# Will this change to a Trainium2 kernel pass its check?

The kernel runs 3 model parts in a row (whispe, codegen350, persimmon) on the 8 cores of one Trainium2 chip. It is written with Tile and Bass and kept as a source tree under src/, which a build step joins into one file. The check builds it, runs it in the instruction-level simulator with the race detector on, and compares the outputs with a reference. The source before the change passes.

## The change

~~~diff
--- a/src/codegen350/attention.py
+++ b/src/codegen350/attention.py
@@ -1,18 +1,18 @@
 from src.common.arena import Banks, Ring
 from src.common.env import F32, P
-from src.common.softmax import Pipeline, Unit, divide
+from src.common.softmax import Pipeline, Unit
 from src.codegen350 import config as C
 def attention(env, st, pool, b):
-    a = env.arena
-    pipe = Pipeline(env, pool, C.SCALE, Banks(a, (0, 1), "c_s"), Banks(a, (2,), "c_t"), *(Ring(a, [f"c.{n}{i}" for i in range(2)]) for n in ("p", "pt")))
+    a, nc = env.arena, env.nc
+    rings = (Ring(a, [f"c.{n}{i}" for i in range(2)]) for n in ("p", "pt"))
+    pipe = Pipeline(env, pool, Banks(a, (0, 1), "c_s"), Banks(a, (2,), "c_t"), *rings, ("act", "dve"))
+    both = a.bank(3, [P, 2, P], F32, "c_m")
     units = []
     for qt in (2 * b + 1, 2 * b):
-        both = a.bank(3, [P, 2, 2, P], F32, f"c_m{qt}") if qt % 2 else both
-        out = (both[:, qt % 2, 0, :], both[:, qt % 2, 1, :])
         for h in range(C.HEADS_HERE):
-            units.append(Unit(st.q, st.k, st.v, h, C.HEAD_DIM, qt, (qt + 1) * P, True, out))
+            units.append(Unit(st.q, st.k, st.v, h, C.HEAD_DIM, qt, (qt + 1) * P, True, lambda qt=qt: both[:, qt % 2, :]))
     def after(u):
         if u.e.start:
-            divide(env, pool, st.mix[:, u.qt * P : (u.qt + 1) * P], *u.out)
+            nc.vector.tensor_copy(st.mix[:, u.qt * P : (u.qt + 1) * P], u.out())
     return pipe.run(units, after)
 
--- a/src/codegen350/mlp.py
+++ b/src/codegen350/mlp.py
@@ -6,7 +6,7 @@
     return slice(b * C.SPAN, (b + 1) * C.SPAN)
 def up(env, st, b):
     def gelu(t, ps):
-        env.nc.scalar.activation(st.hid[:, t, _cols(b)], ps, ACT.Gelu_apprx_tanh, bias=st.cols.col("b_up", t))
+        env.nc.scalar.activation(st.hid[:, t, _cols(b)], ps, ACT.Gelu_apprx_tanh, bias=st.bias[:, 3 + t : 4 + t])
     return hidden(env, Banks(env.arena, (0, 1), "c_up"), st.w_up, lambda kt: env.exchange.inbox.h[b][:, :, kt, :], C.HT, gelu)
 class Down:
     def __init__(self, env, st, b, part):
--- a/src/codegen350/norm_in.py
+++ b/src/codegen350/norm_in.py
@@ -3,7 +3,7 @@
 from src.codegen350 import config as C
 def norm_in(env, st, pool, y0, b, sums):
     x = y0[:, :, b * C.BLOCK : (b + 1) * C.BLOCK]
-    norm_columns(env, pool, sums, st.h_own[:, b, :, :], x, x, C.EPS, st.cols.col("g_a"), st.cols.col("b_a"))
+    norm_columns(env, pool, sums, st.h_own[:, b, :, :], x, x, C.EPS)
     env.exchange.gather(env.exchange.inbox.h[b][:].rearrange("p r k i -> p r (k i)"), st.h_own[:, b, :, :].rearrange("p k i -> p (k i)"))
-    env.nc.vector.tensor_tensor(st.resid[:, b, :, :], x, st.cols.col("b_down").unsqueeze(2).broadcast_to([P, C.KT, C.BLOCK]), op=ALU.add)
+    env.nc.gpsimd.tensor_tensor(st.resid[:, b, :, :], x, st.cols.col("b_down").unsqueeze(2).broadcast_to([P, C.KT, C.BLOCK]), op=ALU.add)
 
--- a/src/codegen350/qkv.py
+++ b/src/codegen350/qkv.py
@@ -1,17 +1,18 @@
 from src.common.arena import Banks
-from src.common.env import ALU, BF16, F32, P
+from src.common.env import ACT, ALU, BF16, F32, P
 from src.codegen350 import config as C
 class Project:
     def __init__(self, env, st, pool):
         self.env, self.st, self.pool = env, st, pool
         self.banks = Banks(env.arena, (0, 1), "c_qkv")
-    def flat(self, w, b):
-        nc = self.env.nc
+    def flat(self, n, b):
+        nc, st = self.env.nc, self.st
+        w = (st.w_k, st.w_q, st.w_v)[n]
         ps = self.banks.take([P, C.SPAN], F32)
         for kt in range(C.KT):
             nc.tensor.matmul(ps[:], w[:, kt, :], self.env.exchange.inbox.h[b][:, :, kt, :], start=kt == 0, stop=kt == C.KT - 1)
         flat = self.pool.tile([P, C.SPAN], BF16, name="flat", bufs=3)
-        nc.scalar.copy(flat[:], ps[:])
+        nc.scalar.activation(flat[:], ps[:], ACT.Identity, bias=st.bias[:, n : n + 1], scale=C.SCALE if n == 1 else 1.0)
         return flat
     def rotate(self, name, flat, b):
         nc, st = self.env.nc, self.st
@@ -29,10 +30,10 @@
             nc.tensor.transpose(turned[:, j, :], flat[:, j * P : (j + 1) * P], self.env.consts.ident[:])
         nc.vector.tensor_copy(st.v[:, 2 * b : 2 * b + 2, :], turned[:])
     def run(self, b):
-        k = self.flat(self.st.w_k, b)
-        q = self.flat(self.st.w_q, b)
+        k = self.flat(0, b)
+        q = self.flat(1, b)
         self.rotate("k", k, b)
-        v = self.flat(self.st.w_v, b)
+        v = self.flat(2, b)
         self.rotate("q", q, b)
         self.turn_values(v, b)
 
--- a/src/codegen350/setup.py
+++ b/src/codegen350/setup.py
@@ -1,5 +1,6 @@
 from src.common.consts import make_pair_swap
-from src.common.env import BF16, F32, P, RANKS
+from src.common.env import ALU, BF16, F32, P
+from src.common.fold import fold_bias, fold_gain
 from src.common.vectors import load_rows, turn_rows
 from src.codegen350 import config as C
 class State:
@@ -15,7 +16,7 @@
     for n in ("cos", "sin"):
         st.tables[n] = const.tile([P, C.TT, C.ROTATED // 2], BF16, name=f"{n}_rows")
         sec.add(st.tables[n], st.tables[n][:], w(n).rearrange("(t p) j -> p t j", p=P))
-    sec.issue()
+    sec.issue(depth=4)
     return st
 def turn(env, st, const, pool):
     nc = env.nc
@@ -34,6 +35,17 @@
         nc.vector.tensor_copy(table[:], turned[:].rearrange("p t q -> p (t q)"))
         setattr(st, name, table)
     st.swap = make_pair_swap(env, const, env.consts.ident, C.HEADS_HERE, C.HEAD_DIM, C.ROTATED)
+def fold(env, st, const):
+    ps = env.arena.bank(7, [P, 3 + C.HT], F32, "fold")
+    for n, name in enumerate(("w_k", "w_q", "w_v")):
+        fold_bias(env, ps[:, n : n + 1], getattr(st, name), st.cols.exact("b_a"))
+    fold_bias(env, ps[:, 3:], st.w_up, st.cols.exact("b_a"))
+    st.bias = const.tile([P, 3 + C.HT], F32, name="c_bias")
+    env.nc.vector.tensor_copy(st.bias[:, :3], ps[:, :3])
+    env.nc.vector.tensor_scalar(st.bias[:, 1:2], ps[:, 1:2], C.SCALE, None, op0=ALU.mult)
+    env.nc.vector.tensor_tensor(st.bias[:, 3:], ps[:, 3:], st.cols.col("b_up"), op=ALU.add)
+    for name in ("w_k", "w_q", "w_v", "w_up"):
+        yield from fold_gain(env, getattr(st, name), st.cols.col("g_a"))
 def place(env, st):
     a = env.arena
     st.h_own = a.place("c.h_own", [P, C.BLOCKS, C.KT, C.BLOCK], BF16)
--- a/src/common/arena.py
+++ b/src/common/arena.py
@@ -13,7 +13,7 @@
 _W2 = _row(_end(_W1), ("c.w_k", 2048), ("c.w_q", 2048), ("c.w_v", 2048), ("c.w_o", 2048), ("c.w_up", 8192), ("c.w_down", 8192))
 _W3 = _row(_end(_W2), ("p.w_up", 32768), ("p.w_down", 32768))
 _HID = _row(0, *[(f"w.hid{b}", 2048) for b in BLOCKS])
-_P_ACT = _row(_W1["w.w_o"][0], ("p.h", 8192), ("p.hid", 4096), ("p.resid", 2048), ("p.xn_own", 512), ("p.twice", 1024))
+_P_ACT = _row(_W1["w.w_o"][0], ("p.hid", 4096), ("p.resid", 2048), ("p.xn_own", 512), ("p.twice", 1024))
 _IN = _row(_end(_W3), *[(f"in.mix{b}", 512) for b in BLOCKS], *[(f"in.h{b}", 4096) for b in BLOCKS], *[(f"in.parts{b}", 4096) for b in BLOCKS], ("in.cols", 1024))
 _FRONT = _row(_end(_IN), *[(f"w.x{t}", 2048) for t in range(6)], ("w.q", 1536), ("w.k", 1536), ("w.v", 1536), ("w.h", 12288))
 _SOFT = _row(_end(_IN), *[(f"w.p{i}", 1536) for i in BLOCKS], *[(f"w.pt{i}", 1536) for i in BLOCKS])
--- /dev/null
+++ b/src/common/fold.py
@@ -0,0 +1,18 @@
+from src.common.env import ALU, P
+def fold_bias(env, ps, w, bias):
+    k_tiles = w.shape[1]
+    for t in range(w.shape[2] // P):
+        for kt in range(k_tiles):
+            env.nc.tensor.matmul(ps[:, t : t + 1], w[:, kt, t * P : (t + 1) * P], bias[:, kt : kt + 1], start=kt == 0, stop=kt == k_tiles - 1)
+def fold_gain(env, w, gain):
+    for kt in range(w.shape[1]):
+        env.nc.gpsimd.tensor_scalar(w[:, kt, :], w[:, kt, :], gain[:, kt : kt + 1], 1.0, op0=ALU.mult, op1=ALU.mult)
+        yield
+def fold_twice(env, w, gain):
+    half = w.shape[1] // 2
+    for kt in range(half):
+        low, high = w[:, kt, :], w[:, kt + half, :]
+        env.nc.scalar.mul(high, high, gain[:, kt + half : kt + half + 1])
+        env.nc.vector.scalar_tensor_tensor(low, low, gain[:, kt : kt + 1], high, op0=ALU.mult, op1=ALU.add)
+        yield
+
--- a/src/common/norms.py
+++ b/src/common/norms.py
@@ -14,7 +14,7 @@
         env.nc.scalar.activation(out, turned, ACT.Identity, bias=bias, scale=gain)
     else:
         env.nc.vector.tensor_scalar(out, turned, gain, bias, op0=ALU.mult, op1=ALU.add)
-def norm_columns(env, pool, sums, out, x, x_bf16, eps, gain=None, bias=None):
+def norm_columns(env, pool, sums, out, x, x_bf16, eps):
     nc = env.nc
     _, tiles, n = x.shape
     dim = tiles * P
@@ -24,14 +24,9 @@
     c = pool.tile(wide, F32, name="lc_c")
     nc.vector.scalar_tensor_tensor(c[:], sums[:, 0, :].unsqueeze(1).broadcast_to(wide), -1.0 / dim, x, op0=ALU.mult, op1=ALU.add)
     sq = pool.tile(wide, BF16, name="lc_sq")
-    nc.vector.tensor_tensor(sq[:], c[:], c[:], op=ALU.mult)
+    nc.scalar.activation(sq[:], c[:], ACT.Square)
     for t in range(tiles):
         nc.tensor.matmul(sums[:, 1, :], env.consts.ones[:], sq[:, t, :], start=t == 0, stop=t == tiles - 1)
-    if gain is not None:
-        nc.vector.tensor_tensor(c[:], c[:], gain.unsqueeze(2).broadcast_to(wide), op=ALU.mult)
     h = rsqrt(env, pool, sums[:, 1, :], 1.0 / dim, eps)
-    scaled = c[:] if bias is not None else out
-    nc.vector.scalar_tensor_tensor(scaled, c[:], -2.0, h[:].unsqueeze(1).broadcast_to(wide), op0=ALU.mult, op1=ALU.mult)
-    if bias is not None:
-        nc.vector.tensor_tensor(out, c[:], bias.unsqueeze(2).broadcast_to(wide), op=ALU.add)
+    nc.vector.scalar_tensor_tensor(out, c[:], -2.0, h[:].unsqueeze(1).broadcast_to(wide), op0=ALU.mult, op1=ALU.mult)
 
--- a/src/common/softmax.py
+++ b/src/common/softmax.py
@@ -6,9 +6,9 @@
         self.e = slice(head * head_dim, (head + 1) * head_dim)
         self.tiles = keys // P
 class Pipeline:
-    def __init__(self, env, pool, scale, scores, turns, p, pt):
-        self.env, self.pool, self.scale = env, pool, scale
-        self.scores, self.turns, self.p, self.pt = scores, turns, p, pt
+    def __init__(self, env, pool, scores, turns, p, pt, copies):
+        self.env, self.pool = env, pool
+        self.scores, self.turns, self.p, self.pt, self.copies, self.n = scores, turns, p, pt, copies, 0
     def score(self, u):
         nc, c = self.env.nc, self.env.consts
         u.s = self.scores.take([P, u.keys], F32)
@@ -20,24 +20,29 @@
             nc.tensor.matmul(u.s[:, u.keys - P :], c.ident[:], c.mask[:], start=False, stop=True, skip_group_check=True)
     def exp(self, u):
         nc = self.env.nc
-        top, shift = (self.pool.tile([P, 1], F32, name=f"sm_{n}", bufs=3) for n in ("max", "shift"))
-        nc.vector.reduce_max(top[:], u.s[:], axis=AXIS.X)
-        nc.vector.tensor_scalar(shift[:], top[:], -self.scale, None, op0=ALU.mult)
+        low, total, inv = (self.pool.tile([P, 1], F32, name=f"sm_{n}", bufs=3) for n in ("low", "sum", "inv"))
+        nc.vector.reduce_max(low[:], u.s[:], axis=AXIS.X, negate=True)
         u.p = self.p.take([P, u.keys], BF16)
-        nc.scalar.activation(u.p[:], u.s[:], ACT.Exp, bias=shift[:], scale=self.scale)
+        nc.scalar.activation(u.p[:], u.s[:], ACT.Exp, bias=low[:], accum_out=total[:])
+        u.total, u.inv = total, inv
+    def divide(self, u):
+        nc = self.env.nc
+        nc.vector.reciprocal(u.inv[:], u.total[:])
+        nc.gpsimd.tensor_scalar(u.p[:], u.p[:], u.inv[:], 1.0, op0=ALU.mult, op1=ALU.mult)
     def turn(self, u):
         nc = self.env.nc
         turned = self.turns.take([P, u.tiles, P], BF16)
         for rt in range(u.tiles):
             nc.tensor.transpose(turned[:, rt, :], u.p[:, rt * P : (rt + 1) * P], self.env.consts.ident[:])
         u.pt = self.pt.take([P, u.tiles, P], BF16)
-        nc.scalar.copy(u.pt[:], turned[:])
+        self.n += 1
+        if self.copies[self.n % len(self.copies)] == "act":
+            nc.scalar.copy(u.pt[:], turned[:])
+        else:
+            nc.vector.tensor_copy(u.pt[:], turned[:])
     def mix(self, u):
-        nc, (mixed, sums) = self.env.nc, u.out
         for rt in range(u.tiles):
-            nc.tensor.matmul(mixed[u.e, :], u.v[:, rt, u.e], u.pt[:, rt, :], start=rt == 0, stop=rt == u.tiles - 1)
-        for rt in range(u.tiles):
-            nc.tensor.matmul(sums[u.e, :], self.env.consts.ones[:, : u.e.stop - u.e.start], u.pt[:, rt, :], start=rt == 0, stop=rt == u.tiles - 1)
+            self.env.nc.tensor.matmul(u.out()[u.e, :], u.v[:, rt, u.e], u.pt[:, rt, :], start=rt == 0, stop=rt == u.tiles - 1)
     def run(self, units, after):
         n = len(units)
         for i in range(-2, n + 1):
@@ -45,15 +50,12 @@
                 self.score(units[i + 2])
             if 0 <= i + 1 < n:
                 self.exp(units[i + 1])
+            if 0 <= i < n:
+                self.divide(units[i])
             if 0 <= i - 1:
                 self.mix(units[i - 1])
                 after(units[i - 1])
             if 0 <= i < n:
                 self.turn(units[i])
             yield i
-def divide(env, pool, out, mixed, sums):
-    inv = pool.tile([P, P], F32, name="sm_inv")
-    env.nc.vector.reciprocal(inv[:], sums)
-    shape = lambda ap: ap.rearrange("p (s i) -> p s i", s=out.shape[1]) if len(out.shape) == 3 else ap
-    env.nc.vector.tensor_tensor(out, shape(mixed), shape(inv[:]), op=ALU.mult)
 
--- a/src/common/stream.py
+++ b/src/common/stream.py
@@ -5,6 +5,9 @@
         self.env = env
         self.ring = [env.tc.alloc_semaphore(f"stream{i}") for i in range(RING)]
         self.used = 0
+    def take(self, n):
+        self.used += n
+        return [self.ring[i % RING] for i in range(self.used - n, self.used)]
     def section(self, name):
         return Section(self, name)
     def place(self, name, dram):
@@ -23,14 +26,28 @@
         step = tile.shape[1] // pieces
         self.group(tile, [(tile[:, i * step : (i + 1) * step, :], src[:, i * step : (i + 1) * step, :]) for i in range(pieces)], queue)
         return tile
-    def issue(self):
-        s = self.stream
-        done = {}
+    def issue(self, depth=None):
+        s, done = self.stream, {}
         with s.env.tc.tile_critical(name=f"stream_{self.name}", done=done):
+            if depth:
+                self._paced(s.take(depth), done)
+                return
             for tile, pairs, queue in self.jobs:
-                sem = s.ring[s.used % RING]
-                s.used += 1
+                (sem,) = s.take(1)
                 for out, src in pairs:
                     queue.dma_start(out, src).then_inc(sem, 16)
                 done[(sem, 16 * len(pairs))] = [tile]
+    def _paced(self, sems, done):
+        n, depth = 0, len(sems)
+        for tile, pairs, queue in self.jobs:
+            last = {}
+            for out, src in pairs:
+                sem, turn = sems[n % depth], n // depth
+                if turn:
+                    queue.wait_ge(sem, 16 * turn)
+                queue.dma_start(out, src).then_inc(sem, 16)
+                last[n % depth] = 16 * (turn + 1)
+                n += 1
+            for k, value in last.items():
+                done.setdefault((sems[k], value), []).append(tile)
 
--- a/src/common/vectors.py
+++ b/src/common/vectors.py
@@ -1,10 +1,13 @@
 from src.common.env import BF16, F32, P
 class Columns:
-    def __init__(self, tile, spans):
-        self.tile, self.spans = tile, spans
+    def __init__(self, tile, exact, spans):
+        self.tile, self.bf16, self.spans = tile, exact, spans
     def col(self, name, t=None):
         a, b = self.spans[name]
         return self.tile[:, a:b] if t is None else self.tile[:, a + t : a + t + 1]
+    def exact(self, name):
+        a, b = self.spans[name]
+        return self.bf16[:, a:b]
 def load_rows(pool, section, vectors, name, queue):
     spans, at = {}, 0
     for key, ap in vectors.items():
@@ -18,11 +21,17 @@
 def turn_rows(env, pool, bank, rows, spans, name):
     at = rows.shape[0]
     env.nc.tensor.transpose(bank[:, :at], rows[:], env.consts.ident[:at, :at])
-    tile = pool.tile([P, at], F32, name=f"{name}_cols")
+    tile, exact = (pool.tile([P, at], d, name=f"{name}_cols{d.name}") for d in (F32, BF16))
     env.nc.vector.tensor_copy(tile[:], bank[:, :at])
-    return Columns(tile, spans)
-def load_broadcast(pool, section, ap, rows, name, queue):
-    tile = pool.tile([rows, ap.shape[0]], BF16, name=name)
-    section.add(tile, tile[:], ap.rearrange("(o n) -> o n", o=1).broadcast_to([rows, ap.shape[0]]), queue)
+    env.nc.vector.tensor_copy(exact[:], bank[:, :at])
+    return Columns(tile, exact, spans)
+def load_row(pool, section, ap, name, queue):
+    tile = pool.tile([1, ap.shape[0]], BF16, name=name)
+    section.add(tile, tile[:], ap.rearrange("(o n) -> o n", o=1), queue)
+    return tile
+def spread_row(env, pool, ps, row, name):
+    env.nc.tensor.matmul(ps, env.consts.ones[:1, :], row[:], start=True, stop=True)
+    tile = pool.tile([P, row.shape[1]], F32, name=name)
+    env.nc.vector.tensor_copy(tile[:], ps)
     return tile
 
--- a/src/persimmon/mlp.py
+++ b/src/persimmon/mlp.py
@@ -6,9 +6,9 @@
     ring = Ring(env.arena, ("p.pos0", "p.pos1"))
     def square_relu(t, ps):
         pos = ring.take([P, C.TOKENS], F32)
-        env.nc.scalar.activation(pos[:], ps, ACT.Relu, bias=st.cols.col("b_up", t))
+        env.nc.scalar.activation(pos[:], ps, ACT.Relu, bias=st.b_up[:, t : t + 1])
         env.nc.vector.tensor_tensor(st.hid[:, t, :], pos[:], pos[:], op=ALU.mult)
-    return hidden(env, Banks(env.arena, (0, 1, 2, 3), "p_up"), st.w_up, lambda kt: st.h[:, kt, :], C.HT, square_relu)
+    return hidden(env, Banks(env.arena, (0, 1, 2, 3), "p_up"), st.w_up[:, : C.KH, :], lambda kt: env.exchange.inbox.h[2][:, :, kt, :], C.HT, square_relu)
 def down(env, st, tt):
     nc, x = env.nc, env.exchange
     banks = Banks(env.arena, (4, 5, 0, 1), "p_dn")
--- a/src/persimmon/norm_in.py
+++ b/src/persimmon/norm_in.py
@@ -1,12 +1,6 @@
-from src.common.env import ALU
 from src.common.norms import norm_columns
 from src.persimmon import config as C
 def norm_in(env, st, pool, y1, sums):
     norm_columns(env, pool, sums, st.xn_own[:], y1, y1, C.EPS)
     env.exchange.gather(env.exchange.inbox.h[2][:].rearrange("p r k i -> p r (k i)"), st.xn_own[:].rearrange("p k i -> p (k i)"))
-def spread_gains(env, st):
-    for kt in range(C.KT):
-        env.nc.vector.tensor_scalar(st.h[:, kt, :].rearrange("p (r i) -> p r i", i=C.BLOCK), env.exchange.inbox.h[2][:, :, kt % C.KH, :],
-                                    st.cols.col("g_m", kt), st.cols.col("b_m", kt), op0=ALU.mult, op1=ALU.add)
-        yield
 
--- a/src/persimmon/setup.py
+++ b/src/persimmon/setup.py
@@ -1,5 +1,6 @@
-from src.common.env import BF16, F32, P
-from src.common.vectors import load_broadcast, load_rows, turn_rows
+from src.common.env import ALU, BF16, F32, P
+from src.common.fold import fold_bias, fold_twice
+from src.common.vectors import load_row, load_rows, spread_row, turn_rows
 from src.persimmon import config as C
 class State:
     pass
@@ -8,16 +9,23 @@
     w = lambda n: env.ins["persimmon_" + n]
     sec = env.stream.section("persimmon")
     st.rows, st.spans = load_rows(const, sec, {k: w(k) for k in ("g_m", "b_m", "b_up")}, "p", None)
-    st.b_down = load_broadcast(const, sec, w("b_down"), P, "p_b_down", None)
+    st.b_down_row = load_row(const, sec, w("b_down"), "p_b_down_row", None)
     for n in ("w_up", "w_down"):
         setattr(st, n, sec.weight(f"p.{n}", w(n), 8))
-    sec.issue()
+    sec.issue(depth=3)
     return st
 def turn(env, st, const):
     st.cols = turn_rows(env, const, env.arena.bank(7, [P, 128], BF16, "cols"), st.rows, st.spans, "p")
+    st.b_down = spread_row(env, const, env.arena.bank(7, [P, C.COLS], F32, "spread")[:], st.b_down_row, "p_b_down")
+def fold(env, st, const):
+    ps = env.arena.bank(7, [P, C.HT], F32, "fold")
+    fold_bias(env, ps, st.w_up, st.cols.exact("b_m"))
+    st.b_up = const.tile([P, C.HT], F32, name="p_b_up")
+    env.nc.vector.tensor_tensor(st.b_up[:], ps[:], st.cols.col("b_up"), op=ALU.add)
+    yield
+    yield from fold_twice(env, st.w_up, st.cols.col("g_m"))
 def place(env, st):
     a = env.arena
-    st.h = a.place("p.h", [P, C.KT, C.TOKENS], BF16)
     st.hid = a.place("p.hid", [P, C.HT, C.TOKENS], BF16)
     st.resid = a.place("p.resid", [P, C.TT, C.COLS], F32)
     st.xn_own = a.place("p.xn_own", [P, C.KH, C.BLOCK], BF16)
--- a/src/schedule.py
+++ b/src/schedule.py
@@ -29,6 +29,7 @@
         steps(att, 7)
         w_merge.merge(env, w, pool, 1)
         steps(att, 1)
+        drain(w_setup.fold(env, w, const))
         c_setup.turn(env, c, const, pool)
         p_setup.turn(env, p, const)
         steps(att, 3)
@@ -36,6 +37,7 @@
         steps(att, 1)
         drain(att, w_mlp.up(env, w, 1), w_mlp.down(env, w, 1, part(0)))
         w_merge.merge(env, w, pool, 2)
+        drain(c_setup.fold(env, c, const))
         drain(w_mlp.up(env, w, 0))
         c_setup.place(env, c)
         sums = w_mlp.finish(env, w, 1, 6)
@@ -46,7 +48,7 @@
         project = c_qkv.Project(env, c, pool)
         project.run(1)
         drain(c_mlp.up(env, c, 1))
-        drain(w_mlp.down(env, w, 2, part(0)))
+        weave(w_mlp.down(env, w, 2, part(0)), p_setup.fold(env, p, const))
         project.run(0)
         down = [c_mlp.Down(env, c, b, part(b)) for b in (0, 1)]
         weave(c_attention.attention(env, c, pool, 1), down[1].mlp())
@@ -61,7 +63,7 @@
         p_norm.norm_in(env, p, pool, y1, sums)
         p_finish.send_residual(env, p, y1)
         drain(down[0].attention())
-        drain(p_norm.spread_gains(env, p), p_mlp.up(env, p))
+        drain(p_mlp.up(env, p))
         c_mlp.finish(env, c, 0, 6)
         c_mlp.rows_out(env, c, 7)
         p_finish.residual(env, p, 6)
--- a/src/whispe/attention.py
+++ b/src/whispe/attention.py
@@ -1,29 +1,26 @@
 from src.common.arena import Banks, Ring
-from src.common.env import F32, P
-from src.common.softmax import Pipeline, Unit, divide
+from src.common.env import ALU, F32, P
+from src.common.softmax import Pipeline, Unit
 from src.whispe import config as C
 def attention(env, st, pool, blocks):
-    a = env.arena
-    pipe = Pipeline(env, pool, C.SCALE, Banks(a, (0, 2), "w_s"), Banks(a, (4, 5), "w_t"), *(Ring(a, [f"w.{n}{i}" for i in range(3)]) for n in ("p", "pt")))
-    units, mixed = [], {}
+    a, nc = env.arena, env.nc
+    rings = (Ring(a, [f"w.{n}{i}" for i in range(3)]) for n in ("p", "pt"))
+    pipe = Pipeline(env, pool, Banks(a, (0, 2), "w_s"), Banks(a, (4, 5), "w_t"), *rings, ("act", "dve", "act"))
+    units, banks = [], {}
     for b in blocks:
         for qt in (2 * b, 2 * b + 1):
             for h in range(C.HEADS_HERE):
-                units.append(Unit(st.q, st.k, st.v, h, C.HEAD_DIM, qt, C.TOKENS, False, _Late(a, mixed, qt, "w_m")))
+                units.append(Unit(st.q, st.k, st.v, h, C.HEAD_DIM, qt, C.TOKENS, False, lambda qt=qt: mixed(qt)))
+    def mixed(qt):
+        if qt not in banks:
+            banks[qt] = a.bank(6, [P, P], F32, "w_m")
+        return banks[qt]
     def after(u):
-        if u.e.start == 0:
-            return
-        b, first = u.qt // 2, u.qt % 2 * 4
-        divide(env, pool, st.mix[b][:, first : first + 4, :], *u.out)
-        if first:
-            env.exchange.scatter(env.exchange.inbox.mix[b][:], st.mix[b][:].rearrange("p s i -> p (s i)"))
+        if u.e.start:
+            b, first = u.qt // 2, u.qt % 2 * 4
+            out, src = st.mix[b][:, first : first + 4, :], mixed(u.qt)[:].rearrange("p (s i) -> p s i", s=4)
+            nc.vector.tensor_scalar(out, src, st.cols.col("b_v"), None, op0=ALU.add)
+            if first:
+                env.exchange.scatter(env.exchange.inbox.mix[b][:], st.mix[b][:].rearrange("p s i -> p (s i)"))
     return pipe.run(units, after)
-class _Late:
-    def __init__(self, arena, seen, qt, name):
-        self.arena, self.seen, self.qt, self.name = arena, seen, qt, name
-    def __iter__(self):
-        if self.qt not in self.seen:
-            self.seen[self.qt] = self.arena.bank(6, [P, 2, P], F32, self.name)
-        both = self.seen[self.qt]
-        return iter((both[:, 0, :], both[:, 1, :]))
 
--- a/src/whispe/merge.py
+++ b/src/whispe/merge.py
@@ -17,7 +17,7 @@
     near = pool.tile([P, C.KT, C.BLOCK], BF16, name="x1_near")
     nc.vector.tensor_tensor(near[:], y, st.x1[:, :, own], op=ALU.add)
     nc.vector.tensor_tensor(st.x1[:, :, own], y, st.x1[:, :, own], op=ALU.add)
-    norm_columns(env, pool, sums, st.h2_own[b][:], st.x1[:, :, own], near[:], C.EPS, st.cols.col("g_m"), st.cols.col("b_m"))
+    norm_columns(env, pool, sums, st.h2_own[b][:], st.x1[:, :, own], near[:], C.EPS)
     env.exchange.gather(box.h[b][:].rearrange("p r k i -> p r (k i)"), st.h2_own[b][:].rearrange("p k i -> p (k i)"))
-    nc.vector.tensor_tensor(st.x1[:, :, own], st.x1[:, :, own], st.cols.col("b_down").unsqueeze(2).broadcast_to([P, C.KT, C.BLOCK]), op=ALU.add)
+    nc.gpsimd.tensor_tensor(st.x1[:, :, own], st.x1[:, :, own], st.cols.col("b_down").unsqueeze(2).broadcast_to([P, C.KT, C.BLOCK]), op=ALU.add)
 
--- a/src/whispe/mlp.py
+++ b/src/whispe/mlp.py
@@ -4,7 +4,7 @@
 from src.whispe import config as C
 def up(env, st, b, banks=(0, 1)):
     def gelu(t, ps):
-        env.nc.scalar.activation(st.hid[b][:, t, :], ps, ACT.Gelu_apprx_tanh, bias=st.cols.col("b_up", t))
+        env.nc.scalar.activation(st.hid[b][:, t, :], ps, ACT.Gelu_apprx_tanh, bias=st.b_up[:, t : t + 1])
     return hidden(env, Banks(env.arena, banks, "w_up"), st.w_up, lambda kt: env.exchange.inbox.h[b][:, :, kt, :], C.HT, gelu)
 def down(env, st, b, part, banks=(2, 3, 4, 5)):
     terms = [(st.w_down[:, ht, :], st.hid[b][:, ht, :]) for ht in range(C.HT)]
--- a/src/whispe/norm_in.py
+++ b/src/whispe/norm_in.py
@@ -15,8 +15,11 @@
         x = self.st.x[tt]
         row_moments(env, self.pool, self.mv[:, tt, :], x[:])
         rsqrt_pool(env, self.rstd[:, one], self.mv[:, tt, 1:2], C.EPS, env.consts.minus_half[:, :1])
-        nc.vector.scalar_tensor_tensor(self.shift[:, one], self.mv[:, tt, 0:1], -1.0, self.rstd[:, one], op0=ALU.mult, op1=ALU.mult)
-        nc.scalar.activation(x[:], x[:], ACT.Identity, bias=self.shift[:, one], scale=self.rstd[:, one])
+        nc.gpsimd.tensor_scalar(self.shift[:, one], self.mv[:, tt, 0:1], self.rstd[:, one], -1.0, op0=ALU.mult, op1=ALU.mult)
+        if tt % 2:
+            nc.gpsimd.tensor_scalar(x[:], x[:], self.rstd[:, one], self.shift[:, one], op0=ALU.mult, op1=ALU.add)
+        else:
+            nc.scalar.activation(x[:], x[:], ACT.Identity, bias=self.shift[:, one], scale=self.rstd[:, one])
     def turn(self, third):
         env, nc = self.env, self.env.nc
         self.turned = [self.banks.take([P, C.KT // 2, C.SPAN], BF16) for _ in range(2)]
--- a/src/whispe/qkv.py
+++ b/src/whispe/qkv.py
@@ -1,5 +1,5 @@
 from src.common.arena import Banks
-from src.common.env import ACT, ALU, F32, P
+from src.common.env import ACT, F32, P
 from src.whispe import config as C
 class Project:
     def __init__(self, env, st):
@@ -12,7 +12,10 @@
         ps = self.banks.take([P, C.SPAN], F32)
         for kt in range(C.KT):
             env.nc.tensor.matmul(ps[:], w[:, kt, :], st.h[:, kt, cols], start=kt == 0, stop=kt == C.KT - 1)
-        env.nc.scalar.activation(out[:, cols], ps[:], ACT.Identity, bias=st.cols.col("b_" + name))
+        if name == "q":
+            env.nc.scalar.activation(out[:, cols], ps[:], ACT.Identity, bias=st.b_q[:], scale=C.SCALE)
+        else:
+            env.nc.scalar.activation(out[:, cols], ps[:], ACT.Identity, bias=st.cols.col("b_k"))
     def values(self, third):
         env, st = self.env, self.st
         ps = self.banks.take([P, 2, P], F32)
@@ -20,6 +23,5 @@
             tt = 2 * third + j
             for kt in range(C.KT):
                 env.nc.tensor.matmul(ps[:, j, :], st.h[:, kt, tt * P : (tt + 1) * P], st.w_v[:, kt, :], start=kt == 0, stop=kt == C.KT - 1)
-        bias = st.b_v[:].unsqueeze(1).broadcast_to([P, 2, P])
-        env.nc.vector.tensor_tensor(st.v[:, 2 * third : 2 * third + 2, :], ps[:], bias, op=ALU.add)
+        env.nc.vector.tensor_copy(st.v[:, 2 * third : 2 * third + 2, :], ps[:])
 
--- a/src/whispe/setup.py
+++ b/src/whispe/setup.py
@@ -1,6 +1,7 @@
 from concourse import bass
-from src.common.env import BF16, F32, P, RANKS
-from src.common.vectors import load_broadcast, load_rows, turn_rows
+from src.common.env import ALU, BF16, F32, P, RANKS
+from src.common.fold import fold_bias, fold_gain
+from src.common.vectors import load_rows, turn_rows
 from src.whispe import config as C
 class State:
     pass
@@ -15,8 +16,7 @@
     st.g_a, st.b_a = (const.tile([P, C.KT], BF16, name=f"w_{n}") for n in ("g_a", "b_a"))
     for n in ("g_a", "b_a"):
         sec.add(getattr(st, n), getattr(st, n)[:], w(n).rearrange("(p t) -> p t", t=C.KT), nc.scalar)
-    st.b_v = load_broadcast(const, sec, w("b_v"), P, "w_b_v", nc.scalar)
-    st.rows, st.spans = load_rows(const, sec, {k: w(k) for k in ("b_q", "b_k", "g_m", "b_m", "b_up", "b_o", "b_down")}, "w", nc.scalar)
+    st.rows, st.spans = load_rows(const, sec, {k: w(k) for k in ("b_q", "b_k", "b_v", "g_m", "b_m", "b_up", "b_o", "b_down")}, "w", nc.scalar)
     for n in ("w_k", "w_q", "w_v"):
         t = a.place(f"w.{n}", [P, C.KT, P], BF16)
         sec.add(t, t[:], w(n).rearrange("(p t) n -> p t n", t=C.KT))
@@ -39,9 +39,17 @@
     st.y0 = a.place("w.y0", [P, C.KT, C.OWN], BF16)
 def place_hidden(env, st):
     st.hid = [env.arena.place(f"w.hid{b}", [P, C.HT, C.SPAN], BF16) for b in range(C.BLOCKS)]
+def fold(env, st, const):
+    ps = env.arena.bank(7, [P, C.HT], F32, "fold")
+    fold_bias(env, ps, st.w_up, st.cols.exact("b_m"))
+    st.b_up = const.tile([P, C.HT], F32, name="w_b_up")
+    env.nc.vector.tensor_tensor(st.b_up[:], ps[:], st.cols.col("b_up"), op=ALU.add)
+    yield from fold_gain(env, st.w_up, st.cols.col("g_m"))
 def turn(env, st, const):
     st.cols = turn_rows(env, const, env.arena.bank(7, [P, 128], BF16, "cols"), st.rows, st.spans, "w")
     st.gain, st.bias = (const.tile([P, C.KT], F32, name=f"w_{n}_a32") for n in ("g", "b"))
     env.nc.vector.tensor_copy(st.gain[:], st.g_a[:])
     env.nc.vector.tensor_copy(st.bias[:], st.b_a[:])
+    st.b_q = const.tile([P, 1], F32, name="w_b_q")
+    env.nc.vector.tensor_scalar(st.b_q[:], st.cols.col("b_q"), C.SCALE, None, op0=ALU.mult)
 
~~~

## Review

Nothing has been printed yet apart from the change itself. In which order does src/schedule.py issue the three kernels' steps?

~~~text
$ cat -n src/schedule.py | sed -n '1,80p'
1	from src.codegen350 import attention as c_attention
2	from src.codegen350 import mlp as c_mlp
3	from src.codegen350 import norm_in as c_norm
4	from src.codegen350 import qkv as c_qkv
5	from src.codegen350 import setup as c_setup
6	from src.common.env import BF16, P, RANKS
7	from src.common.exchange import Exchange
8	from src.common.mlp import drain, weave
9	from src.common.stream import Stream
10	from src.persimmon import finish as p_finish
11	from src.persimmon import mlp as p_mlp
12	from src.persimmon import norm_in as p_norm
13	from src.persimmon import setup as p_setup
14	from src.whispe import attention as w_attention
15	from src.whispe import merge as w_merge
16	from src.whispe import mlp as w_mlp
17	from src.whispe import norm_in as w_norm
18	from src.whispe import qkv as w_qkv
19	from src.whispe import setup as w_setup
20	def run(env, stack, const, pool):
21	    env.stream = Stream(env)
22	    w, c, p = w_setup.load(env, const), c_setup.load(env, const), p_setup.load(env, const)
23	    env.exchange = Exchange(env, stack, 24)
24	    w_setup.place(env, w)
25	    with env.tc.manual_schedule():
26	        att = whispe_front(env, const, pool, w)
27	        w_setup.place_hidden(env, w)
28	        part = lambda n: env.arena.place(f"part{n % 2}", [P, RANKS, 256], BF16)
29	        steps(att, 7)
30	        w_merge.merge(env, w, pool, 1)
31	        steps(att, 1)
32	        c_setup.turn(env, c, const, pool)
33	        p_setup.turn(env, p, const)
34	        steps(att, 3)
35	        w_merge.merge(env, w, pool, 0)
36	        steps(att, 1)
37	        drain(att, w_mlp.up(env, w, 1), w_mlp.down(env, w, 1, part(0)))
38	        w_merge.merge(env, w, pool, 2)
39	        drain(w_mlp.up(env, w, 0))
40	        c_setup.place(env, c)
41	        sums = w_mlp.finish(env, w, 1, 6)
42	        c_norm.norm_in(env, c, pool, w.y0, 1, sums)
43	        drain(w_mlp.down(env, w, 0, part(1)), w_mlp.up(env, w, 2))
44	        sums = w_mlp.finish(env, w, 0, 7)
45	        c_norm.norm_in(env, c, pool, w.y0, 0, sums)
46	        project = c_qkv.Project(env, c, pool)
47	        project.run(1)
48	        drain(c_mlp.up(env, c, 1))
49	        drain(w_mlp.down(env, w, 2, part(0)))
50	        project.run(0)
51	        down = [c_mlp.Down(env, c, b, part(b)) for b in (0, 1)]
52	        weave(c_attention.attention(env, c, pool, 1), down[1].mlp())
53	        drain(down[1].attention())
54	        w_mlp.finish(env, w, 2, 7)
55	        drain(c_mlp.up(env, c, 0))
56	        weave(c_attention.attention(env, c, pool, 0), down[0].mlp())
57	        w_mlp.rows_out(env, w, 0)
58	        sums = c_mlp.finish(env, c, 1, 1)
59	        p_setup.place(env, p)
60	        y1 = c.y1[:, :, 32:64]
61	        p_norm.norm_in(env, p, pool, y1, sums)
62	        p_finish.send_residual(env, p, y1)
63	        drain(down[0].attention())
64	        drain(p_norm.spread_gains(env, p), p_mlp.up(env, p))
65	        c_mlp.finish(env, c, 0, 6)
66	        c_mlp.rows_out(env, c, 7)
67	        p_finish.residual(env, p, 6)
68	        drain(p_mlp.down(env, p, 0), p_mlp.down(env, p, 1))
69	        p_finish.finish(env, p, 0, 2)
70	        p_finish.finish(env, p, 1, 3)
71	def whispe_front(env, const, pool, w):
72	    norm, project = w_norm.NormIn(env, w, pool), w_qkv.Project(env, w)
73	    for tt in range(2):
74	        norm.moments(tt)
75	    w_setup.turn(env, w, const)
76	    for third in range(3):
77	        norm.turn(third)
78	        norm.affine(third)
79	        for tt in range(2 * third + 2, min(6, 2 * third + 4)):
80	            norm.moments(tt)
~~~

The change edits the plan of src/common/arena.py. Which byte ranges overlap, and how do place, bank and Ring release the earlier tensors?

~~~text
$ cat -n src/common/arena.py | sed -n '1,54p'
1	from concourse import mybir
2	BANK, FLOAT32 = 2048, mybir.dt.float32
3	BLOCKS = range(3)
4	def _row(base, *items):
5	    out = {}
6	    for name, size in items:
7	        out[name] = (base, size)
8	        base += size
9	    return out
10	def _end(row):
11	    return max(a + n for a, n in row.values())
12	_W1 = _row(0, ("w.w_k", 2048), ("w.w_q", 2048), ("w.w_v", 2048), ("w.w_o", 16384), ("w.w_up", 8192), ("w.w_down", 8192))
13	_W2 = _row(_end(_W1), ("c.w_k", 2048), ("c.w_q", 2048), ("c.w_v", 2048), ("c.w_o", 2048), ("c.w_up", 8192), ("c.w_down", 8192))
14	_W3 = _row(_end(_W2), ("p.w_up", 32768), ("p.w_down", 32768))
15	_HID = _row(0, *[(f"w.hid{b}", 2048) for b in BLOCKS])
16	_P_ACT = _row(_W1["w.w_o"][0], ("p.h", 8192), ("p.hid", 4096), ("p.resid", 2048), ("p.xn_own", 512), ("p.twice", 1024))
17	_IN = _row(_end(_W3), *[(f"in.mix{b}", 512) for b in BLOCKS], *[(f"in.h{b}", 4096) for b in BLOCKS], *[(f"in.parts{b}", 4096) for b in BLOCKS], ("in.cols", 1024))
18	_FRONT = _row(_end(_IN), *[(f"w.x{t}", 2048) for t in range(6)], ("w.q", 1536), ("w.k", 1536), ("w.v", 1536), ("w.h", 12288))
19	_SOFT = _row(_end(_IN), *[(f"w.p{i}", 1536) for i in BLOCKS], *[(f"w.pt{i}", 1536) for i in BLOCKS])
20	_C_ACT = _row(_end(_IN), ("c.h_own", 1024), ("c.resid", 2048), ("c.q", 1024), ("c.k", 1024), ("c.v", 1024), ("c.mix", 1024), ("c.hid", 4096),
21	              *[(f"c.p{i}", 1024) for i in range(2)], *[(f"c.pt{i}", 1024) for i in range(2)], ("c.y1", 1024))
22	_PART = _row(_FRONT["w.h"][0], ("part0", 4096), ("part1", 4096), ("w.rows", 2048), ("c.rows", 2048))
23	_BACK = _row(_end(_FRONT), *[(f"w.mix{b}", 512) for b in BLOCKS], ("w.x1", 3072), *[(f"w.h2_own{b}", 512) for b in BLOCKS], ("w.y0", 1536), ("w.own", 2048))
24	_P_BACK = _row(_end(_FRONT), ("p.x_flat", 1024), ("p.y2", 1024), ("p.pos0", 1024), ("p.pos1", 1024))
25	PLAN = {**_W1, **_W2, **_W3, **_HID, **_P_ACT, **_IN, **_FRONT, **_SOFT, **_C_ACT, **_PART, **_BACK, **_P_BACK}
26	class Arena:
27	    def __init__(self, env, stack):
28	        self.sbuf = stack.enter_context(env.tc.tile_pool(name="arena", bufs=1))
29	        self.psum = stack.enter_context(env.tc.psum_pool(name="banks", bufs=1))
30	    def place(self, name, shape, dtype):
31	        at, size = PLAN[name]
32	        n = {"bfloat16": 2, "float32": 4}[dtype.name]
33	        for d in shape[1:]:
34	            n *= d
35	        assert n <= size, (name, n, size)
36	        return self.sbuf.tile(list(shape), dtype, name=name.replace(".", "_"), offset=at)
37	    def bank(self, first, shape, dtype, name):
38	        return self.psum.tile(list(shape), dtype, name=name, tag=f"bank{first}_{name}", offset=first * BANK)
39	    def norm_bank(self, first, name):
40	        both = self.bank(first, [128, 320], FLOAT32, name)
41	        return both[:, :256].rearrange("p (k i) -> p k i", k=8), both[:, 256:].rearrange("p (j i) -> p j i", j=2)
42	class Banks:
43	    def __init__(self, arena, firsts, name):
44	        self.arena, self.firsts, self.name, self.n = arena, firsts, name, 0
45	    def take(self, shape, dtype):
46	        first = self.firsts[self.n % len(self.firsts)]
47	        self.n += 1
48	        return self.arena.bank(first, shape, dtype, self.name)
49	class Ring:
50	    def __init__(self, arena, names):
51	        self.arena, self.names, self.n = arena, names, 0
52	    def take(self, shape, dtype):
53	        self.n += 1
54	        return self.arena.place(self.names[(self.n - 1) % len(self.names)], shape, dtype)
~~~

The change paces sections in src/common/stream.py. How many semaphores are in the ring, and which jobs and queues does a section hold?

~~~text
$ cat -n src/common/stream.py | sed -n '1,35p'
1	from src.common.env import BF16, P
2	RING = 26
3	class Stream:
4	    def __init__(self, env):
5	        self.env = env
6	        self.ring = [env.tc.alloc_semaphore(f"stream{i}") for i in range(RING)]
7	        self.used = 0
8	    def section(self, name):
9	        return Section(self, name)
10	    def place(self, name, dram):
11	        k, n = dram.shape
12	        return self.env.arena.place(name, [P, k // P, n], BF16)
13	class Section:
14	    def __init__(self, stream, name):
15	        self.stream, self.name, self.jobs = stream, name, []
16	    def add(self, tile, out, dram, queue=None):
17	        self.group(tile, [(out, dram)], queue)
18	    def group(self, tile, pairs, queue=None):
19	        self.jobs.append((tile, pairs, queue or self.stream.env.nc.sync))
20	    def weight(self, name, dram, pieces=1, queue=None):
21	        tile = self.stream.place(name, dram)
22	        src = dram.rearrange("(t p) n -> p t n", p=P)
23	        step = tile.shape[1] // pieces
24	        self.group(tile, [(tile[:, i * step : (i + 1) * step, :], src[:, i * step : (i + 1) * step, :]) for i in range(pieces)], queue)
25	        return tile
26	    def issue(self):
27	        s = self.stream
28	        done = {}
29	        with s.env.tc.tile_critical(name=f"stream_{self.name}", done=done):
30	            for tile, pairs, queue in self.jobs:
31	                sem = s.ring[s.used % RING]
32	                s.used += 1
33	                for out, src in pairs:
34	                    queue.dma_start(out, src).then_inc(sem, 16)
35	                done[(sem, 16 * len(pairs))] = [tile]
~~~

src/common/stream.py showed a ring of 26 semaphores, one per job, with the sync queue as default; the file did not name the jobs. How many jobs does the whispe section hold, and on which queues?

~~~text
$ cat -n src/whispe/setup.py | sed -n '1,46p'
1	from concourse import bass
2	from src.common.env import BF16, F32, P, RANKS
3	from src.common.vectors import load_broadcast, load_rows, turn_rows
4	from src.whispe import config as C
5	class State:
6	    pass
7	def load(env, const):
8	    nc, a = env.nc, env.arena
9	    st = State()
10	    w = lambda n: env.ins["whispe_" + n]
11	    sec = env.stream.section("whispe")
12	    st.x = [a.place(f"w.x{tt}", [P, C.DIM], BF16) for tt in range(C.TT)]
13	    for tt in range(C.TT):
14	        sec.add(st.x[tt], st.x[tt][:], w("x")[tt * P : (tt + 1) * P, :])
15	    st.g_a, st.b_a = (const.tile([P, C.KT], BF16, name=f"w_{n}") for n in ("g_a", "b_a"))
16	    for n in ("g_a", "b_a"):
17	        sec.add(getattr(st, n), getattr(st, n)[:], w(n).rearrange("(p t) -> p t", t=C.KT), nc.scalar)
18	    st.b_v = load_broadcast(const, sec, w("b_v"), P, "w_b_v", nc.scalar)
19	    st.rows, st.spans = load_rows(const, sec, {k: w(k) for k in ("b_q", "b_k", "g_m", "b_m", "b_up", "b_o", "b_down")}, "w", nc.scalar)
20	    for n in ("w_k", "w_q", "w_v"):
21	        t = a.place(f"w.{n}", [P, C.KT, P], BF16)
22	        sec.add(t, t[:], w(n).rearrange("(p t) n -> p t n", t=C.KT))
23	        setattr(st, n, t)
24	    st.own = a.place("w.own", [C.OWN, C.DIM], BF16)
25	    own = [bass.ds(env.rank * C.BLOCK + b * C.BLOCK * RANKS, C.BLOCK) for b in range(C.BLOCKS)]
26	    sec.group(st.own, [(st.own[b * C.BLOCK : (b + 1) * C.BLOCK, :], w("x")[own[b], :]) for b in range(C.BLOCKS)])
27	    for n, pieces in (("w_o", 4), ("w_up", 2), ("w_down", 2)):
28	        setattr(st, n, sec.weight(f"w.{n}", w(n), pieces))
29	    sec.issue()
30	    return st
31	def place(env, st):
32	    a, blocks = env.arena, range(C.BLOCKS)
33	    st.h = a.place("w.h", [P, C.KT, C.TOKENS], BF16)
34	    st.q, st.k = (a.place(f"w.{n}", [P, C.TOKENS], BF16) for n in "qk")
35	    st.v = a.place("w.v", [P, C.TT, P], BF16)
36	    st.mix = [a.place(f"w.mix{b}", [P, RANKS, C.BLOCK], BF16) for b in blocks]
37	    st.x1 = a.place("w.x1", [P, C.KT, C.OWN], F32)
38	    st.h2_own = [a.place(f"w.h2_own{b}", [P, C.KT, C.BLOCK], BF16) for b in blocks]
39	    st.y0 = a.place("w.y0", [P, C.KT, C.OWN], BF16)
40	def place_hidden(env, st):
41	    st.hid = [env.arena.place(f"w.hid{b}", [P, C.HT, C.SPAN], BF16) for b in range(C.BLOCKS)]
42	def turn(env, st, const):
43	    st.cols = turn_rows(env, const, env.arena.bank(7, [P, 128], BF16, "cols"), st.rows, st.spans, "w")
44	    st.gain, st.bias = (const.tile([P, C.KT], F32, name=f"w_{n}_a32") for n in ("g", "b"))
45	    env.nc.vector.tensor_copy(st.gain[:], st.g_a[:])
46	    env.nc.vector.tensor_copy(st.bias[:], st.b_a[:])
~~~

The change makes these hazards: a paced section's tile with several transfers can stand under several (semaphore, value) pairs of done; sync now blocks on its own waits; bank 7 gains fold and spread tiles; p.hid moves to byte 6144. The schedule lines did not show the definition of weave or drain. Does weave in src/common/mlp.py finish both generators when their lengths differ, and which banks does it use?

~~~text
$ cat -n src/common/mlp.py | sed -n '1,49p'
1	from src.common.env import F32, P
2	SPAN, BLOCK = 256, 32
3	def hidden(env, banks, w, src, tiles, evacuate):
4	    nc = env.nc
5	    k_tiles = w.shape[1]
6	    for t in range(tiles):
7	        ps = banks.take([P, SPAN], F32)
8	        for kt in range(k_tiles):
9	            nc.tensor.matmul(ps[:], w[:, kt, t * P : (t + 1) * P], src(kt), start=kt == 0, stop=kt == k_tiles - 1)
10	        evacuate(t, ps[:])
11	        yield
12	class Partial:
13	    def __init__(self, env, banks, part, tiles, engines):
14	        self.env, self.part, self.tiles, self.engines = env, part, tiles, engines
15	        self.banks, self.open = banks, {}
16	    def add(self, terms, first, last):
17	        nc = self.env.nc
18	        for pair in range(self.tiles // 2):
19	            ps = self.open.get(pair) or self.banks.take([P, 2, SPAN], F32)
20	            self.open[pair] = ps
21	            for j in range(2):
22	                out = slice((2 * pair + j) * P, (2 * pair + j + 1) * P)
23	                for n, (w, src) in enumerate(terms):
24	                    start = first and n == 0 and j == 0
25	                    nc.tensor.matmul(ps[:, j, :], w[:, out], src, start=start, stop=last and n == len(terms) - 1, skip_group_check=True)
26	            if last:
27	                self._evacuate(pair, ps)
28	            yield
29	    def _evacuate(self, pair, ps):
30	        nc = self.env.nc
31	        dst = self.part[:, :, 2 * pair * BLOCK : (2 * pair + 2) * BLOCK].rearrange("p s (j i) -> p j s i", j=2)
32	        src = ps[:].rearrange("p j (s i) -> p j s i", i=BLOCK)
33	        if self.engines[pair % len(self.engines)] == "act":
34	            nc.scalar.copy(dst, src)
35	        else:
36	            nc.vector.tensor_copy(dst, src)
37	def total(env, ps, parts, ident):
38	    for r in range(8):
39	        env.nc.tensor.matmul(ps, ident[:], parts[:, r, :], start=r == 0, stop=r == 7)
40	def drain(*stages):
41	    for stage in stages:
42	        for _ in stage:
43	            pass
44	def weave(main, *others, every=1):
45	    rest = (step for other in others for step in other)
46	    for n, _ in enumerate(main):
47	        if n % every == every - 1:
48	            next(rest, None)
49	    drain(rest)
~~~

The stream and setup lines did not show how load_rows counts jobs. How many jobs does load_rows in src/common/vectors.py add, and what size has its tile?

~~~text
$ cat -n src/common/vectors.py | sed -n '1,27p'
1	from src.common.env import BF16, F32, P
2	class Columns:
3	    def __init__(self, tile, spans):
4	        self.tile, self.spans = tile, spans
5	    def col(self, name, t=None):
6	        a, b = self.spans[name]
7	        return self.tile[:, a:b] if t is None else self.tile[:, a + t : a + t + 1]
8	def load_rows(pool, section, vectors, name, queue):
9	    spans, at = {}, 0
10	    for key, ap in vectors.items():
11	        n = ap.shape[0] // P
12	        spans[key] = (at, at + n)
13	        at += n
14	    assert at <= P, (name, at)
15	    rows = pool.tile([at, P], BF16, name=f"{name}_rows")
16	    section.group(rows, [(rows[spans[k][0] : spans[k][1], :], ap.rearrange("(n p) -> n p", p=P)) for k, ap in vectors.items()], queue)
17	    return rows, spans
18	def turn_rows(env, pool, bank, rows, spans, name):
19	    at = rows.shape[0]
20	    env.nc.tensor.transpose(bank[:, :at], rows[:], env.consts.ident[:at, :at])
21	    tile = pool.tile([P, at], F32, name=f"{name}_cols")
22	    env.nc.vector.tensor_copy(tile[:], bank[:, :at])
23	    return Columns(tile, spans)
24	def load_broadcast(pool, section, ap, rows, name, queue):
25	    tile = pool.tile([rows, ap.shape[0]], BF16, name=name)
26	    section.add(tile, tile[:], ap.rearrange("(o n) -> o n", o=1).broadcast_to([rows, ap.shape[0]]), queue)
27	    return tile
~~~

src/common/stream.py hands tile_critical a done map from (semaphore, value) to a list. Where do the docs state the rules of done?

~~~text
$ grep -rnE 'done=|`done`|done map' docs
(library or docs, not printed)
~~~

The change brings negate into reduce_max and accum_out into the Exp. What do the library files say of the accum_out of activation, and of negate in a max reduction?

~~~text
$ grep -rnE 'def reduce_max|negate *:|negate=|accum_out.*(overwr|zero|initial|add)|acc_flags|def activation' lib/concourse
(library or docs, not printed)
~~~

The mlp and schedule lines did not show who else takes bank 7. Which calls take banks over the whole of src/?

~~~text
$ grep -rnE 'Banks\(|\.bank\(|norm_bank\(|gpsimd|\.sync\.|norm_columns\(|dma_start' src
src/common/arena.py:39:    def norm_bank(self, first, name):
src/common/arena.py:40:        both = self.bank(first, [128, 320], FLOAT32, name)
src/common/arena.py:48:        return self.arena.bank(first, shape, dtype, self.name)
src/common/stream.py:34:                    queue.dma_start(out, src).then_inc(sem, 16)
src/common/rsqrt.py:23:    nc.gpsimd.tensor_scalar(out, var, eps, 1.0, op0=ALU.add, op1=ALU.mult)
src/common/rsqrt.py:24:    nc.gpsimd.tensor_tensor(out, out, power, op=ALU.pow)
src/common/norms.py:17:def norm_columns(env, pool, sums, out, x, x_bf16, eps, gain=None, bias=None):
src/whispe/norm_in.py:9:        self.banks = Banks(env.arena, range(4), "turn")
src/whispe/mlp.py:8:    return hidden(env, Banks(env.arena, banks, "w_up"), st.w_up, lambda kt: env.exchange.inbox.h[b][:, :, kt, :], C.HT, gelu)
src/whispe/mlp.py:11:    yield from Partial(env, Banks(env.arena, banks, "w_dn"), part, C.KT, ("dve", "act")).add(terms, True, True)
src/whispe/mlp.py:15:    ps, sums = env.arena.norm_bank(bank, "w_sum")
src/whispe/mlp.py:21:    ps = env.arena.bank(bank, [C.OWN, C.DIM], BF16, "w_rows")
src/whispe/mlp.py:27:    env.exchange.to_zero(y0[:, :], lambda r: by_core[r], rows[:], lambda: nc.sync.dma_start(env.outs[0][:, :], y0[:, :]))
src/whispe/setup.py:43:    st.cols = turn_rows(env, const, env.arena.bank(7, [P, 128], BF16, "cols"), st.rows, st.spans, "w")
src/whispe/merge.py:6:    ps = env.arena.bank(7, [P, C.KT, C.OWN], BF16, "own")
src/whispe/merge.py:13:    y, sums = env.arena.norm_bank(7, "w_y")
src/whispe/merge.py:20:    norm_columns(env, pool, sums, st.h2_own[b][:], st.x1[:, :, own], near[:], C.EPS, st.cols.col("g_m"), st.cols.col("b_m"))
src/whispe/attention.py:7:    pipe = Pipeline(env, pool, C.SCALE, Banks(a, (0, 2), "w_s"), Banks(a, (4, 5), "w_t"), *(Ring(a, [f"w.{n}{i}" for i in range(3)]) for n in ("p", "pt")))
src/whispe/attention.py:26:            self.seen[self.qt] = self.arena.bank(6, [P, 2, P], F32, self.name)
src/whispe/qkv.py:7:        self.banks = Banks(env.arena, (4, 5, 6, 7), "qkv")
src/persimmon/norm_in.py:5:    norm_columns(env, pool, sums, st.xn_own[:], y1, y1, C.EPS)
src/persimmon/mlp.py:11:    return hidden(env, Banks(env.arena, (0, 1, 2, 3), "p_up"), st.w_up, lambda kt: st.h[:, kt, :], C.HT, square_relu)
src/persimmon/mlp.py:14:    banks = Banks(env.arena, (4, 5, 0, 1), "p_dn")
src/persimmon/setup.py:17:    st.cols = turn_rows(env, const, env.arena.bank(7, [P, 128], BF16, "cols"), st.rows, st.spans, "p")
src/persimmon/finish.py:6:        env.nc.gpsimd.tensor_copy(st.twice[:, half, :, :], y1)
src/persimmon/finish.py:10:    nc.gpsimd.tensor_copy(st.x_flat[:].rearrange("p k (r i) -> p k r i", i=C.BLOCK), env.exchange.inbox.cols[:].rearrange("p r k i -> p k r i"))
src/persimmon/finish.py:11:    ps = env.arena.bank(bank, [P, C.TT, 2, P], BF16, "p_res")
src/persimmon/finish.py:19:    ps = env.arena.bank(bank, [P, C.COLS], F32, "p_sum")
src/persimmon/finish.py:24:    env.exchange.to_zero(box.h[tt][:], lambda r: whole[:, r, :], st.y2[:, tt, :], lambda: nc.sync.dma_start(out, whole))
src/codegen350/norm_in.py:6:    norm_columns(env, pool, sums, st.h_own[:, b, :, :], x, x, C.EPS, st.cols.col("g_a"), st.cols.col("b_a"))
src/codegen350/mlp.py:10:    return hidden(env, Banks(env.arena, (0, 1), "c_up"), st.w_up, lambda kt: env.exchange.inbox.h[b][:, :, kt, :], C.HT, gelu)
src/codegen350/mlp.py:14:        self.sum = Partial(env, Banks(env.arena, (4, 5, 6, 7), "c_dn"), part, C.KT, ("dve", "act"))
src/codegen350/mlp.py:23:    ps, sums = env.arena.norm_bank(bank, "c_sum")
src/codegen350/mlp.py:29:    ps = env.arena.bank(bank, [C.OWN, C.DIM], BF16, "c_rows")
src/codegen350/mlp.py:35:    env.exchange.to_zero(y1[:, :], lambda r: by_core[r], rows[:], lambda: nc.sync.dma_start(env.outs[1][:, :], y1[:, :]))
src/codegen350/setup.py:22:    st.cols = turn_rows(env, const, env.arena.bank(7, [P, 128], BF16, "cols"), st.rows, st.spans, "c")
src/codegen350/setup.py:25:        nc.gpsimd.memset(wide[:], rest)
src/codegen350/setup.py:29:                nc.gpsimd.tensor_copy(pair[:, :, :, two], rows[:])
src/codegen350/setup.py:30:        turned = env.arena.bank(7, [P, C.TT, P], BF16, "table")
src/codegen350/attention.py:7:    pipe = Pipeline(env, pool, C.SCALE, Banks(a, (0, 1), "c_s"), Banks(a, (2,), "c_t"), *(Ring(a, [f"c.{n}{i}" for i in range(2)]) for n in ("p", "pt")))
(44 lines in all)
~~~

The docs grep pointed to docs/trainium-docs/programming-models/02-tile.md lines 118 to 160: a tile listed at more than one key counts as done once every one of those values is reached, and counting starts at the entry of the section. Do waits in the body on its own semaphores, or several values of one semaphore, break a rule there?

~~~text
$ cat -n docs/trainium-docs/programming-models/02-tile.md | sed -n '116,168p'
(library or docs, not printed)
~~~

The grep in lib/concourse pointed to bass_primitives_rust.pyi lines 581 to 603 for negate. Do the lines around 585 say whether the result or the input is negated?

~~~text
$ cat -n lib/concourse/bass_primitives_rust.pyi | sed -n '555,612p'
(library or docs, not printed)
~~~

The bank grep named bank 7 in merge, cols and table, and in the Banks (4, 5, 6, 7) of qkv and c_dn. Which tile at bank 7 does src/whispe/merge.py read last, and where does each merge use gpsimd or the x1 tile after norm_columns?

~~~text
$ cat -n src/whispe/merge.py | sed -n '1,22p'
1	from src.common.env import ALU, BF16, P
2	from src.common.norms import norm_columns
3	from src.whispe import config as C
4	def turn_input(env, st):
5	    nc = env.nc
6	    ps = env.arena.bank(7, [P, C.KT, C.OWN], BF16, "own")
7	    for kt in range(C.KT):
8	        nc.tensor.transpose(ps[:, kt, :], st.own[:, kt * P : (kt + 1) * P], env.consts.ident[: C.OWN, : C.OWN])
9	    nc.vector.tensor_tensor(st.x1[:], ps[:], st.cols.col("b_o").unsqueeze(2).broadcast_to([P, C.KT, C.OWN]), op=ALU.add)
10	def merge(env, st, pool, b):
11	    nc, box = env.nc, env.exchange.inbox
12	    own = slice(b * C.BLOCK, (b + 1) * C.BLOCK)
13	    y, sums = env.arena.norm_bank(7, "w_y")
14	    for ct in range(C.KT):
15	        for r in range(C.KT):
16	            nc.tensor.matmul(y[:, ct, :], st.w_o[:, r, ct * P : (ct + 1) * P], box.mix[b][:, r, :], start=r == 0, stop=r == C.KT - 1)
17	    near = pool.tile([P, C.KT, C.BLOCK], BF16, name="x1_near")
18	    nc.vector.tensor_tensor(near[:], y, st.x1[:, :, own], op=ALU.add)
19	    nc.vector.tensor_tensor(st.x1[:, :, own], y, st.x1[:, :, own], op=ALU.add)
20	    norm_columns(env, pool, sums, st.h2_own[b][:], st.x1[:, :, own], near[:], C.EPS, st.cols.col("g_m"), st.cols.col("b_m"))
21	    env.exchange.gather(box.h[b][:].rearrange("p r k i -> p r (k i)"), st.h2_own[b][:].rearrange("p k i -> p (k i)"))
22	    nc.vector.tensor_tensor(st.x1[:, :, own], st.x1[:, :, own], st.cols.col("b_down").unsqueeze(2).broadcast_to([P, C.KT, C.BLOCK]), op=ALU.add)
~~~

merge.py reads bank 7 through vector and norm_columns before its gather; 02-tile.md lines 147 to 161 showed that several keys per tile and waits on own semaphores are served, with the entry count added to waits. The lines read did not define negate or accum_out numerically, so both stay open. Does the changed kernel pass?

## Verdict

1. The change paces two load sections, folds norm gains into weights and norm biases into the bias columns used after them, divides probabilities before mixing, and moves work to gpsimd.
2. Pacing: stream.py has 26 semaphores. Jobs are now 16 for whispe, plus 4 and 3 taken, 23, so none is shared between sections. Each DMA waits for its predecessor on its semaphore, so a value names exact transfers. 02-tile.md line 147 has a tile under several keys finish when all are reached. Sync waits for earlier loads of its own section, so no cycle.
3. Folds: schedule.py places each after its model's turn and before its model's first up, and codegen350's also before its first project. The bias matmuls precede the gain in program order; Tile orders the tile accesses. Weave drains the rest of the persimmon fold. The woven whispe down uses banks 2 to 5, the fold bank 7.
4. Memory: p.hid to p.twice now span bytes 6144 to 13824, inside w.w_o, last read by merge 2 before p_setup.place. The arena ends at 195072; const and scratch likely change little, but were not summed.
5. inbox.h[2] is now read by persimmon up; its finish sends into h[0] and h[1].
6. Rings: p of i+1 replaces units whose turn is already issued; pt likewise.
7. Algebra: scale enters q and its bias; b_v is added after weights that sum to 1; persimmon halves share xn.
8. The heaviest risk, still open, is negate and accum_out: likely the negated maximum and a fresh sum. Rounding likely stays within tolerance.

Forecast: passes.

## The check

~~~text
tile_stack_whispe_codegen350_persimmon.py: 31 modules, 1021 lines
Relative error of output 0 in the simulator: 3.471e-03
Relative error of output 1 in the simulator: 5.085e-03
Relative error of output 2 in the simulator: 5.965e-03
1 passed
~~~

## What the pass rests on

The check passed, with relative errors of 3.471e-03, 5.085e-03 and 5.965e-03, so negate and accum_out, left open in the trace, gave outputs within tolerance; their rules remain unread. The patch takes away the paced wait alone. Does any detector or comparison then report a failure, and of which kind?

In src/common/stream.py, _paced lets the sync queue wait for 16 * turn before it issues the next transfer on the same semaphore. This keeps one transfer per semaphore in flight, so each value listed in done names completed transfers. Without the wait, two or more transfers increment one semaphore together, and increments of a later transfer can satisfy the value of an earlier tile. A reader such as the codegen350 row transpose or persimmon's fold_bias can then start before its tile is loaded. The simulator should report a semaphore race or a data race.

~~~diff
--- a/src/common/stream.py
+++ b/src/common/stream.py
@@ -43,8 +43,6 @@
             last = {}
             for out, src in pairs:
                 sem, turn = sems[n % depth], n // depth
-                if turn:
-                    queue.wait_ge(sem, 16 * turn)
                 queue.dma_start(out, src).then_inc(sem, 16)
                 last[n % depth] = 16 * (turn + 1)
                 n += 1
~~~

The build accepts the patch; the run then stops with SemaphoreRace on a stream semaphore, since transfers in flight together increment it while a reader waits for an intermediate value. RaceCondition is the less likely outcome.

~~~text
tile_stack_whispe_codegen350_persimmon.py: 31 modules, 1019 lines
E   concourse.bass_interp.WorkerRaceCondition: Worker process crashed during simulation: 1 (exit code 1), 2 (exit code 1), 3 (exit code 1), 4 (exit code 1), 5 (exit code 1), 6 (exit code 1), 7 (exit code 1), 8 (exit code 1)
E   Worker 1 raised bass_rust.SemaphoreRace: PE (I-10402) waits for semaphore $119 stream18 >= 32, which can be met by SP (I-208) (incremented it to 32) and also by SP (I-212) (incremented it to 48): on hardware the wait may pass after either.
E   (The other workers' errors are in this exception's `raised`, and on stderr.)
1 failed
~~~

## Why

In src/common/stream.py the changed _paced puts several sync-queue transfers on one semaphore, with four semaphores for codegen350 and three for persimmon. Its queue.wait_ge(sem, 16 * turn) holds back the next transfer on a semaphore until the earlier ones there have added 16 each, so a value in done names particular transfers. The changed kernel passed. With that wait alone removed, worker 1 reported SemaphoreRace: PE waits for stream18 >= 32, which SP's I-208 and also I-212 can meet. The runs do not isolate the folds, the softmax change or the new gpsimd work.

In these runs, the kernel held where a listed value could be reached only through the transfers it stood for, and failed where a later transfer's increment could also meet the wait.

Read before the verdict: src/schedule.py:1-80, src/common/arena.py:1-54, src/common/stream.py:1-35, src/whispe/setup.py:1-46, src/common/mlp.py:1-49, src/common/vectors.py:1-27, docs/trainium-docs/programming-models/02-tile.md:116-168, lib/concourse/bass_primitives_rust.pyi:555-612, src/whispe/merge.py:1-22.
